# Will this change to a Trainium2 kernel pass its check?

The kernel runs 3 model parts in a row (gemma, jetmoe, whisper) on the 8 cores of one Trainium2 chip. It is written with Tile and Bass and kept as a source tree under src/, which a build step joins into one file. The check builds it, runs it in the instruction-level simulator with the race detector on, and compares the outputs with a reference. The source before the change passes.

## The change

~~~diff
--- a/src/gemma/config.py
+++ b/src/gemma/config.py
@@ -7,7 +7,8 @@
 COLS = D // N_CORES
 FF = 9216
 FC = FF // N_CORES
-NG = 3
+NH = FC // 128
+FIRST = 6
 EPS = 1e-6
 ROOT_D = 1.0 / 48.0
 CAP = 50.0
--- a/src/gemma/down.py
+++ b/src/gemma/down.py
@@ -3,12 +3,12 @@
 from src.common.matmul import accumulate, scaled_sum
 from src.common.norms import square_sum
 from src.common.types import ALU, P, SP
-from src.gemma.config import COLS, D, NG, ROOT_D
+from src.gemma.config import COLS, D, FIRST, NH, ROOT_D
 from src.gemma.oproj import scale
-ORDER = [(r, g, j) for some in (range(6), (6, 7)) for g in range(NG) for r in some for j in range(3)]
+ORDER = [(r, n) for some in (range(6), (6, 7)) for n in range(NH) for r in some]
 def down(k, t):
     nc, y = k.nc, k.map.bank("y2", [P, COLS], turn=t)
-    pairs = [(k.hid[t, g][:, r, j, :], k.w_down[9 * r + 3 * g + j]) for r, g, j in ORDER]
+    pairs = [(k.hid[t, n // FIRST][:, r, n % FIRST, :], k.w_down[NH * r + n]) for r, n in ORDER]
     half = len(pairs) // 2
     k.half_product = accumulate(nc, y[:], pairs[:half], last=False)
     yield
--- a/src/gemma/loads.py
+++ b/src/gemma/loads.py
@@ -1,7 +1,7 @@
 import concourse.bass as bass
 from src.common.stream import Load, as_row, by_partition, by_tile, in_steps, whole
 from src.common.types import N_CORES, P
-from src.gemma.config import COLS, D
+from src.gemma.config import COLS, D, FC, FIRST
 def load_gain(k):
     k.stream.aside(k.nc.scalar, [(k.ga_raw[:], by_partition(k.ins["g_a"]))])
 def load_columns(k):
@@ -28,21 +28,24 @@
     wo = in_steps(k.wo, by_tile(ins["w_o"]), 2)
     loads = [x(0), x(1), wk, Load([k.rot_raw], tables), wv, x(2), x(3)]
     loads += [Load([k.g2_raw, k.gm_raw, k.gr_raw], small), wq, wo]
-    names = ("w_gate", "w_up")
-    loads += [*(main_rows(k, name, 0, 2) for name in names), *(rest(k, name) for name in names)]
+    loads += [main_rows(k, "w_gate", 0, 1), rest(k, "w_gate")]
     k.stream.section("gemma_first", loads, window=[(8, 8)])
-def main_rows(k, name, g, step):
-    w = k.w_all[name, g]
+def main_rows(k, name, part, step):
+    w, cols = k.w_main[name, part], (slice(0, P * FIRST), slice(P * FIRST, FC))[part]
     dst = w[:].rearrange("p (R j) c -> p R j c", j=2)
-    src = k.ins[name].rearrange("(R q) c -> R q c", q=COLS)[:, 0:256, 384 * g : 384 * (g + 1)]
+    src = k.ins[name].rearrange("(R q) c -> R q c", q=COLS)[:, 0:256, cols]
     src = src.rearrange("R (p j) c -> p R j c", j=2)
     cuts = [(slice(r, r + step), j) for r in range(0, N_CORES, step) for j in range(2)]
     return Load([w], [(dst[:, rs, j, :], src[:, rs, j, :]) for rs, j in cuts])
-def load_gate_up(k, g, after):
-    k.map.free(f"w{g}")
+def load_first_up(k, after):
+    k.map.free("w1")
+    k.w_main["w_up", 0] = k.map.tile("w1", "w_up0", [P, 16, P * FIRST])
+    k.stream.section("gemma_up", [main_rows(k, "w_up", 0, 4), rest(k, "w_up")], after=after)
+def load_others(k):
+    k.map.free("w2")
     for name in ("w_gate", "w_up"):
-        k.w_all[name, g] = k.map.tile(f"w{g}", f"{name}{g}", [P, 16, 384])
-    k.stream.section(f"gemma_gate_up{g}", [main_rows(k, name, g, 8) for name in ("w_gate", "w_up")], after=after)
+        k.w_main[name, 1] = k.map.tile("w2", f"{name}1", [P, 16, FC - P * FIRST])
+    k.stream.section("gemma_others", [main_rows(k, name, 1, 8) for name in ("w_gate", "w_up")])
 def load_down(k, region, count, old=None):
     k.map.free(old or region)
     rows = k.ins["w_down"].rearrange("(n i p) c -> n p i c", p=P, i=2)
--- a/src/gemma/mlp.py
+++ b/src/gemma/mlp.py
@@ -1,48 +1,63 @@
 from src.common.exchange import slots
 from src.common.matmul import accumulate
-from src.common.steps import critical, gated
-from src.common.types import AF, P
-from src.gemma.config import KD
+from src.common.steps import critical, gated, step
+from src.common.types import AF, ALU, P
+from src.gemma.config import FIRST, KD, NH
 NAMES = ("w_gate", "w_up")
-def hidden_pairs(k, name, g, t, j):
-    f = P * (3 * g + j)
-    w = k.w_all[name, g][:, :, P * j : P * j + P]
+def hidden_pairs(k, name, n, t):
+    part = n // FIRST
+    at, f = P * (n - FIRST * part), P * n
+    w = k.w_main[name, part][:, :, at : at + P]
     main = [(w[:, kk, :], k.h_main[t][:, kk, :]) for kk in range(16)]
     return main + [(k.w_rest[name][:, kk - 16, f : f + P], k.h_rest[t][:, kk - 16, :]) for kk in range(16, KD)]
+def halves(phase):
+    if phase < 2:
+        return [(NAMES[phase], range(0, 3)), (NAMES[phase], range(3, FIRST))]
+    return [(name, range(FIRST, NH)) for name in NAMES]
 def spread_scale(k, t):
     return k.r2[:, t : t + 1, :].to_broadcast([P, 3, P])
-def gate_up(k, g, t, n):
-    nc, i = k.nc, n % 2
-    ps = {name: k.map.bank(name, [P, 3, P], turn=n) for name in NAMES}
-    for m in range(6):
-        name, j = NAMES[m // 3], m % 3
-        accumulate(nc, ps[name][:, j, :], hidden_pairs(k, name, g, t, j))
+def first_gate(k, t):
+    nc, products = k.nc, []
+    banks = [k.map.bank(name, [P, 3, P], turn=t) for name in NAMES]
+    for ps, (name, tiles) in zip(banks, halves(0)):
+        products += [(ps[:, j, :], name, n) for j, n in enumerate(tiles)]
+    for m, (out, name, n) in enumerate(products):
+        accumulate(nc, out, hidden_pairs(k, name, n, t))
         if m % 2:
             yield
-    r2, h = spread_scale(k, t), k.hid_mine[n % len(k.hid_mine)]
-    scratch = k.gate[:], k.gelu[i][:], k.up[i][:]
-    gated(nc, AF.Gelu_apprx_tanh, h[:], ps["w_gate"][:], ps["w_up"][:], r2, scratch)
-def gate_up_pipeline(k, g, t, n):
-    nc, i, (pe, dve, act) = k.nc, n % 2, k.sems.steps()
-    ps = {name: k.map.bank(name + "_section", [P, 3, P], turn=n) for name in NAMES}
-    gelu, up, h = k.gelu[i], k.up[i], k.hid_mine[n % len(k.hid_mine)]
-    read = [*(k.w_all[name, g] for name in NAMES), *k.w_rest.values(), k.h_main[t], k.h_rest[t]]
-    done = {
-        (pe, 2): read,
-        (dve, 1): [ps["w_gate"]],
-        (dve, 2): [ps["w_up"], k.r2],
-        (act, 1): [k.gate],
-        (dve, 3): [gelu, up, h],
-    }
-    r2 = spread_scale(k, t)
-    with critical(k, f"gate_up{n}", done):
-        for name in NAMES:
-            for j in range(3):
-                last = accumulate(nc, ps[name][:, j, :], hidden_pairs(k, name, g, t, j))
+    for h, ps in enumerate(banks):
+        nc.vector.tensor_tensor(out=k.gate[h][:], in0=ps[:], in1=spread_scale(k, t), op=ALU.mult)
+        out = k.first_gelu[t][:, 3 * h : 3 * h + 3, :]
+        nc.scalar.activation(out=out, in_=k.gate[h][:], func=AF.Gelu_apprx_tanh)
+def unit(k, phase, t, i):
+    nc, (pe, dve, act) = k.nc, k.sems.steps()
+    ps = [k.map.bank(name + "_section", [P, 3, P], turn=i) for name in NAMES]
+    gelu, up, gate = k.gelu[i % 2], k.up[i % 2], k.gate[0]
+    h, r2, first = k.hid_mine[i % len(k.hid_mine)], spread_scale(k, t), k.first_gelu[t]
+    names = {name for name, _ in halves(phase)}
+    read = [*(k.w_main[name, phase // 2] for name in names), *(k.w_rest[name] for name in names), k.h_main[t], k.h_rest[t]]
+    done = {(pe, 2): read}
+    if phase == 1:
+        done |= {(dve, 1): [ps[0]], (dve, 3): [ps[1], k.r2], (dve, 4): [up, h, first]}
+    else:
+        done |= {(dve, 1): [ps[0]], (dve, 2): [ps[1], k.r2], (act, 1): [gate], (dve, 3): [gelu, up, h]}
+    with critical(k, f"gate_up{phase}{t}", done):
+        for bank, (name, tiles) in zip(ps, halves(phase)):
+            for j, n in enumerate(tiles):
+                last = accumulate(nc, bank[:, j, :], hidden_pairs(k, name, n, t))
             last.then_inc(pe, 1)
-        scratch = k.gate[:], gelu[:], up[:]
-        gated(nc, AF.Gelu_apprx_tanh, h[:], ps["w_gate"][:], ps["w_up"][:], r2, scratch, (pe, dve, act))
-def send_hidden(k, g, t, n):
-    src = k.hid_mine[n % len(k.hid_mine)]
-    k.ex_hid.everyone(k.hid[t, g][:], src[:], **slots(2)).wait()
+        if phase == 2:
+            scratch = gate[:], gelu[:], up[:]
+            gated(nc, AF.Gelu_apprx_tanh, h[:, 0 : NH - FIRST, :], ps[0][:], ps[1][:], r2, scratch, (pe, dve, act))
+            return
+        for half, bank in enumerate(ps):
+            at = slice(3 * half, 3 * half + 3)
+            scale = dict(out=up[:], in0=bank[:], in1=r2, op=ALU.mult)
+            step(nc.vector, [(pe, half + 1), (dve, 2 * half)], lambda: nc.vector.tensor_tensor(**scale), dve)
+            product = dict(out=h[:, at, :], in0=up[:], in1=first[:, at, :], op=ALU.mult)
+            step(nc.vector, [(dve, 2 * half + 1)], lambda: nc.vector.tensor_tensor(**product), dve)
+def send_hidden(k, phase, t, i):
+    landing = k.hid[t, phase - 1]
+    src = k.hid_mine[i % len(k.hid_mine)][:, 0 : landing.shape[2], :]
+    k.ex_hid.everyone(landing[:], src, **slots(2)).wait()
 
--- a/src/gemma/order_attention.py
+++ b/src/gemma/order_attention.py
@@ -2,7 +2,7 @@
 from src.common.types import ACT, DVE, P
 from src.gemma.attention import attend, make_mask
 from src.gemma.config import KD, NT
-from src.gemma.loads import load_attention, load_columns, load_gain, load_gate_up
+from src.gemma.loads import load_attention, load_columns, load_first_up, load_gain
 from src.gemma.oproj import mlp_input, output_projection, residual, share
 from src.gemma.plan import open_early, place_attention, place_loads, place_mlp
 from src.gemma.qkv import (
@@ -99,7 +99,7 @@
     run(o3, 1)
     share(k, 0, "x")
     mlp_input(k, 1)
-    load_gate_up(k, 1, k.last_x1T)
+    load_first_up(k, k.last_x1T)
     run(o3)
 def attention_half(k):
     for part in (begin, project, attention, output):
--- a/src/gemma/order_mlp.py
+++ b/src/gemma/order_mlp.py
@@ -1,15 +1,16 @@
 from src.common.order import run
 from src.gemma.config import NT
 from src.gemma.down import down, output_columns
-from src.gemma.loads import load_down, load_gate_up
-from src.gemma.mlp import gate_up, gate_up_pipeline, send_hidden
+from src.gemma.loads import load_down, load_others
+from src.gemma.mlp import first_gate, send_hidden, unit
 from src.gemma.oproj import mlp_input, mlp_scale, residual, share
-from src.gemma.plan import place_hidden
+from src.gemma.plan import place_gelu, place_hidden
 def first_units(k):
     k.hid = {}
     place_hidden(k, range(3))
+    place_gelu(k)
     s0, s1, s2, s3 = (mlp_scale(k, t) for t in range(NT))
-    u0, u1, u2, u3 = (gate_up(k, 0, t, t) for t in range(NT))
+    u0, u1, u2, u3 = (first_gate(k, t) for t in range(NT))
     share(k, 3, "y")
     share(k, 1, "x")
     run(u0, 1)
@@ -34,31 +35,27 @@
     run(s2, 1)
     place_hidden(k, (3,))
     k.ex.settle()
-    k.ex_hid = k.net.open(k.hid.values(), sends=12, lanes=5)
-    load_gate_up(k, 2, None)
-    load_down(k, "wo", 8)
-    send_hidden(k, 0, 0, 0)
-    send_hidden(k, 0, 1, 1)
+    k.ex_hid = k.net.open(k.hid.values(), sends=8, lanes=3)
+    load_others(k)
     run(u3, 1)
     run(s2)
     run(u2)
-    send_hidden(k, 0, 2, 2)
     run(u3, 1)
     run(s3, 1)
     run(u3, 1)
     run(s3)
     run(u3)
-    send_hidden(k, 0, 3, 3)
-def other_units(k, g):
-    if g == 1:
+def other_units(k, phase):
+    if phase == 1:
         load_down(k, "w0", 21)
     for t in range(NT):
-        n = NT * g + t
-        if n >= len(k.hid_mine):
-            k.ex_hid.release(k.hid_mine[n % len(k.hid_mine)])
-        gate_up_pipeline(k, g, t, n)
-        send_hidden(k, g, t, n)
-    if g == 1:
+        i = NT * (phase - 1) + t
+        if i >= len(k.hid_mine):
+            k.ex_hid.release(k.hid_mine[i % len(k.hid_mine)])
+        unit(k, phase, t, i)
+        send_hidden(k, phase, t, i)
+    if phase == 1:
+        load_down(k, "wo", 8)
         load_down(k, "w1_down", 7, "w1")
 def down_tile(k, t, between=None):
     steps = down(k, t)
--- a/src/gemma/plan.py
+++ b/src/gemma/plan.py
@@ -1,6 +1,6 @@
 from src.common.arena import Space
 from src.common.types import F32, N_CORES, P
-from src.gemma.config import COLS, D, FC, HD, KD, NG, NT, T
+from src.gemma.config import COLS, D, FC, FIRST, HD, KD, NH, NT, T
 def place_loads(k):
     m: Space = k.map
     k.ga_raw = m.tile("work", "ga_raw", [P, KD])
@@ -14,10 +14,8 @@
     k.g2_raw = m.tile("w1", "g2_raw", [1, 2, COLS])
     k.gm_raw = m.tile("work", "gm_raw", [P, 2])
     k.gr_raw = m.tile("work", "gr_raw", [16, 2])
-    k.w_all, k.w_rest, k.w_down = {}, {}, []
-    for name in ("w_gate", "w_up"):
-        k.w_rest[name] = m.tile("wr", f"{name}_rest", [P, 2, FC])
-        k.w_all[name, 0] = m.tile("w0", f"{name}0", [P, 16, 384])
+    k.w_main, k.w_down = {("w_gate", 0): m.tile("w0", "w_gate0", [P, 16, P * FIRST])}, []
+    k.w_rest = {name: m.tile("wr", f"{name}_rest", [P, 2, FC]) for name in ("w_gate", "w_up")}
 def place_attention(k):
     m = k.map
     k.xT = [m.tile("hid1", f"xT{u}", [P, KD, 256]) for u in range(2)]
@@ -56,17 +54,22 @@
     k.x1T = [(m.tile("work", f"x1T{t}", [P, 2, P]), m.tile("work", f"x1r{t}", [16, 2, P])) for t in range(NT)]
     k.r2 = m.tile("work", "r2", [P, NT, P], F32)
     k.diag = m.tile("work", "diag", [P, P], F32)
-    k.gate = m.tile("work", "gate", [P, 3, P], F32)
+    k.gate = [m.tile("work", "gate0", [P, 3, P], F32)]
     k.gelu = [m.tile("work", f"gelu{i}", [P, 3, P]) for i in range(2)]
     k.up = [m.tile("work", f"up{i}", [P, 3, P]) for i in range(2)]
-    k.hid_mine = [m.tile("work", f"hid_mine{i}", [P, 3, P]) for i in range(5)]
+    k.hid_mine = [m.tile("work", f"hid_mine{i}", [P, FIRST, P]) for i in range(3)]
 def open_early(k):
     landing = [*k.k_raw, *k.v, *k.mixT, *k.rows.values(), *k.h_main, *k.h_rest]
     k.ex = k.net.open(landing, sends=24, lanes=6)
 def place_hidden(k, tiles):
     for t in tiles:
         k.map.free(f"hid{t}")
-        k.hid.update({(t, g): k.map.tile(f"hid{t}", f"hid{t}{g}", [P, N_CORES, 3, P]) for g in range(NG)})
+        for part, n in enumerate((FIRST, NH - FIRST)):
+            k.hid[t, part] = k.map.tile(f"hid{t}", f"hid{t}{part}", [P, N_CORES, n, P])
+def place_gelu(k):
+    k.map.free("wo")
+    k.first_gelu = [k.map.tile("wo", f"first_gelu{t}", [P, FIRST, P]) for t in range(NT)]
+    k.gate.append(k.map.tile("wo", "gate1", [P, 3, P], F32))
 def place_output(k):
     m = k.map
     m.free("h2", "w2", "wr")
~~~

## Review

The change reshapes the gate and up weights, the hidden exchange and the load order. Which tiles share the regions w0, w1, w2, wo, wr, work and hid0 to hid3 in src/gemma/plan.py before the change?

~~~text
$ cat -n src/gemma/plan.py | sed -n '1,77p'
1	from src.common.arena import Space
2	from src.common.types import F32, N_CORES, P
3	from src.gemma.config import COLS, D, FC, HD, KD, NG, NT, T
4	def place_loads(k):
5	    m: Space = k.map
6	    k.ga_raw = m.tile("work", "ga_raw", [P, KD])
7	    k.rot_raw = m.tile("w1", "rot_raw", [P, 2, NT, P])
8	    k.x = [m.tile("hid0", f"x{t}", [P, D]) for t in range(NT)]
9	    k.wq = m.tile("hid2", "wq", [P, KD, HD])
10	    k.wk = m.tile("hid2", "wk", [P, KD, P])
11	    k.wv = m.tile("hid2", "wv", [P, KD, P])
12	    k.wo = m.tile("wo", "wo", [P, 16, COLS])
13	    k.xs = m.tile("work", "xs", [P, NT, COLS])
14	    k.g2_raw = m.tile("w1", "g2_raw", [1, 2, COLS])
15	    k.gm_raw = m.tile("work", "gm_raw", [P, 2])
16	    k.gr_raw = m.tile("work", "gr_raw", [16, 2])
17	    k.w_all, k.w_rest, k.w_down = {}, {}, []
18	    for name in ("w_gate", "w_up"):
19	        k.w_rest[name] = m.tile("wr", f"{name}_rest", [P, 2, FC])
20	        k.w_all[name, 0] = m.tile("w0", f"{name}0", [P, 16, 384])
21	def place_attention(k):
22	    m = k.map
23	    k.xT = [m.tile("hid1", f"xT{u}", [P, KD, 256]) for u in range(2)]
24	    k.mixT = [m.tile("hid3", f"mixT{t}", [P, N_CORES, 2, P]) for t in range(NT)]
25	    k.cs = m.tile("w1", "cs", [P, 3, T])
26	    k.rot = m.tile("w1", "rot", [P, 2, NT, P])
27	    k.k_mine = [m.tile("w2", f"k_mine{u}", [P, 256]) for u in range(2)]
28	    k.v_mine = [m.tile("w2", f"v_mine{u}", [P, 2, P]) for u in range(2)]
29	    k.k_raw = [m.tile("w1", f"k_raw{u}", [P, 2, 256]) for u in range(2)]
30	    k.kT = [m.tile("w1", f"kT{u}", [P, 2, 256]) for u in range(2)]
31	    k.v = [m.tile("w1", f"v{u}", [P, 2, 2, P]) for u in range(2)]
32	    k.tmp_k = [m.tile("w1", f"tmp_k{i}", [P, 2, 256]) for i in range(2)]
33	    k.tmp_q = [m.tile("w1", f"tmp_q{i}", [P, 2, P]) for i in range(2)]
34	    k.q_raw = [m.tile("w1", f"q_raw{i}", [P, 2, P]) for i in range(2)]
35	    k.qT = [m.tile("w2", f"qT{t}", [P, 2, P]) for t in range(NT)]
36	    k.mix = [m.tile("w2", f"mix{t}", [P, 2, P]) for t in range(NT)]
37	    k.att = [
38	        m.tiles("w2", [(f"th{i}", [P, 384], F32), (f"p{i}", [P, 384]), (f"pT{i}", [P, 384])])
39	        | m.tiles("work", [(f"st{i}", [P, 8], F32)])
40	        for i in range(2)
41	    ]
42	    k.yg = [m.tile("w2", f"yg{t}", [P, COLS], F32) for t in range(NT)]
43	    k.junk = m.tile("keep", "junk", [P, COLS])
44	    k.junk_x = m.tile("w2", "junk_x", [P, D])
45	    k.sx, k.sx_eps, k.ra = (m.tile("work", name, [P, NT], F32) for name in ("sx", "sx_eps", "ra"))
46	def place_mlp(k):
47	    m = k.map
48	    k.h_main = [m.tile("h2", f"h_main{t}", [P, 16, P]) for t in range(NT)]
49	    k.h_rest = [m.tile("h2", f"h_rest{t}", [P, 2, P]) for t in range(NT)]
50	    k.row = {n: m.tile("work", f"row_{n}", [P, P]) for n in "yx"}
51	    k.rows = {n: m.tile("work", f"rows_{n}", [P, P]) for n in "yx"}
52	    k.parts = {n: [m.tile("work", f"parts_{n}{t}", [P, 2]) for t in range(NT)] for n in "yx"}
53	    k.mine = [m.tile("keep", f"mine{t}", [P, 8], F32) for t in range(NT)]
54	    k.r = [m.tile("keep", f"roots{t}", [P, 8], F32) for t in range(NT)]
55	    k.x1 = m.tile("keep", "x1_mine", [P, NT, COLS])
56	    k.x1T = [(m.tile("work", f"x1T{t}", [P, 2, P]), m.tile("work", f"x1r{t}", [16, 2, P])) for t in range(NT)]
57	    k.r2 = m.tile("work", "r2", [P, NT, P], F32)
58	    k.diag = m.tile("work", "diag", [P, P], F32)
59	    k.gate = m.tile("work", "gate", [P, 3, P], F32)
60	    k.gelu = [m.tile("work", f"gelu{i}", [P, 3, P]) for i in range(2)]
61	    k.up = [m.tile("work", f"up{i}", [P, 3, P]) for i in range(2)]
62	    k.hid_mine = [m.tile("work", f"hid_mine{i}", [P, 3, P]) for i in range(5)]
63	def open_early(k):
64	    landing = [*k.k_raw, *k.v, *k.mixT, *k.rows.values(), *k.h_main, *k.h_rest]
65	    k.ex = k.net.open(landing, sends=24, lanes=6)
66	def place_hidden(k, tiles):
67	    for t in tiles:
68	        k.map.free(f"hid{t}")
69	        k.hid.update({(t, g): k.map.tile(f"hid{t}", f"hid{t}{g}", [P, N_CORES, 3, P]) for g in range(NG)})
70	def place_output(k):
71	    m = k.map
72	    m.free("h2", "w2", "wr")
73	    k.y2 = [m.tile("mine", f"y2_{i}", [P, COLS], F32) for i in range(2)]
74	    k.row["z"], k.rows["z"] = (m.tile("mine", name, [P, P]) for name in ("row_z", "rows_z"))
75	    k.parts["z"] = [m.tile("mine", f"parts_z{t}", [P, 2]) for t in range(NT)]
76	    k.out_all = [m.tile("rows", f"out{t}", [P, N_CORES, COLS]) for t in range(NT)]
77	    k.ex_out = k.net.open([k.rows["z"], *k.out_all], sends=8, lanes=8)
~~~

src/common/arena.py likely holds the Space class that src/gemma/plan.py imports according to the change. How does a region get its bytes, and what do tile, free and bank do?

~~~text
$ cat -n src/common/arena.py | sed -n '1,52p'
1	from src.common.plan import BANKS, BANK_BYTES, N_BANKS, PLAN, SBUF_BYTES
2	from src.common.types import BF16, F32, I32
3	_BYTES = {BF16: 2, F32: 4, I32: 4}
4	_ALIGN = 32
5	def bytes_of(shape, dtype):
6	    size = _BYTES[dtype]
7	    for n in shape[1:]:
8	        size *= n
9	    return -(-size // _ALIGN) * _ALIGN
10	class Arena:
11	    def __init__(self, sbuf, psum):
12	        self.sbuf, self.psum = sbuf, psum
13	        self.claims = {}
14	        self.names = set()
15	        self.bank_tiles = 0
16	    def claim(self, layer, region):
17	        key = layer, region
18	        if key not in self.claims:
19	            start, size = PLAN[layer][region]
20	            assert start % _ALIGN == 0 and start + size <= SBUF_BYTES, key
21	            for other, (lo, hi, _) in self.claims.items():
22	                assert start + size <= lo or hi <= start, f"{key} lies on {other}, which is not free"
23	            self.claims[key] = [start, start + size, 0]
24	        return self.claims[key]
25	    def tile(self, layer, region, name, shape, dtype):
26	        claim, size = self.claim(layer, region), bytes_of(shape, dtype)
27	        start, end, used = claim
28	        assert start + used + size <= end, f"{layer} {region}: no room for {name}, {used} + {size} of {end - start}"
29	        assert (layer, name) not in self.names, f"two tiles of {layer} are named {name}"
30	        self.names.add((layer, name))
31	        claim[2] += size
32	        return self.sbuf.tile(list(shape), dtype, name=f"{layer}_{name}", offset=start + used)
33	    def bank(self, layer, bank, shape, dtype, name):
34	        assert 0 <= bank and bank + -(-bytes_of(shape, dtype) // BANK_BYTES) <= N_BANKS
35	        self.bank_tiles += 1
36	        return self.psum.tile(list(shape), dtype, name=f"{layer}_{name}_{self.bank_tiles}", offset=bank * BANK_BYTES)
37	class Space:
38	    def __init__(self, arena, layer):
39	        self.arena, self.layer = arena, layer
40	    def tile(self, region, name, shape, dtype=BF16):
41	        return self.arena.tile(self.layer, region, name, shape, dtype)
42	    def tiles(self, region, specs):
43	        return {name: self.tile(region, name, *spec) for name, *spec in specs}
44	    def free(self, *regions):
45	        for region in regions:
46	            del self.arena.claims[self.layer, region]
47	    def banks(self, what):
48	        return BANKS[self.layer][what]
49	    def bank(self, what, shape, dtype=F32, turn=0):
50	        bank = BANKS[self.layer].get(what, what)
51	        bank = bank[turn % len(bank)] if isinstance(bank, tuple) else bank
52	        return self.arena.bank(self.layer, bank, shape, dtype, what)
~~~

The arena.py lines showed that free only removes the claim. How do the steps in src/gemma/order_mlp.py stand before the change, and which regions do they free and when?

~~~text
$ cat -n src/gemma/order_mlp.py | sed -n '1,80p'
1	from src.common.order import run
2	from src.gemma.config import NT
3	from src.gemma.down import down, output_columns
4	from src.gemma.loads import load_down, load_gate_up
5	from src.gemma.mlp import gate_up, gate_up_pipeline, send_hidden
6	from src.gemma.oproj import mlp_input, mlp_scale, residual, share
7	from src.gemma.plan import place_hidden
8	def first_units(k):
9	    k.hid = {}
10	    place_hidden(k, range(3))
11	    s0, s1, s2, s3 = (mlp_scale(k, t) for t in range(NT))
12	    u0, u1, u2, u3 = (gate_up(k, 0, t, t) for t in range(NT))
13	    share(k, 3, "y")
14	    share(k, 1, "x")
15	    run(u0, 1)
16	    residual(k, 2)
17	    run(u0, 1)
18	    share(k, 2, "x")
19	    mlp_input(k, 2)
20	    run(s0, 1)
21	    run(u0, 1)
22	    residual(k, 3)
23	    run(s0)
24	    run(u0)
25	    run(u1, 1)
26	    share(k, 3, "x")
27	    mlp_input(k, 3)
28	    run(u1, 1)
29	    run(s1, 1)
30	    run(u1, 1)
31	    run(s1)
32	    run(u1)
33	    run(u2, 3)
34	    run(s2, 1)
35	    place_hidden(k, (3,))
36	    k.ex.settle()
37	    k.ex_hid = k.net.open(k.hid.values(), sends=12, lanes=5)
38	    load_gate_up(k, 2, None)
39	    load_down(k, "wo", 8)
40	    send_hidden(k, 0, 0, 0)
41	    send_hidden(k, 0, 1, 1)
42	    run(u3, 1)
43	    run(s2)
44	    run(u2)
45	    send_hidden(k, 0, 2, 2)
46	    run(u3, 1)
47	    run(s3, 1)
48	    run(u3, 1)
49	    run(s3)
50	    run(u3)
51	    send_hidden(k, 0, 3, 3)
52	def other_units(k, g):
53	    if g == 1:
54	        load_down(k, "w0", 21)
55	    for t in range(NT):
56	        n = NT * g + t
57	        if n >= len(k.hid_mine):
58	            k.ex_hid.release(k.hid_mine[n % len(k.hid_mine)])
59	        gate_up_pipeline(k, g, t, n)
60	        send_hidden(k, g, t, n)
61	    if g == 1:
62	        load_down(k, "w1_down", 7, "w1")
63	def down_tile(k, t, between=None):
64	    steps = down(k, t)
65	    run(steps, 1)
66	    if t:
67	        share(k, t - 1, "z")
68	    if t == 3:
69	        output_columns(k, 1)
70	    if between:
71	        between()
72	    run(steps, 1)
73	    if t == 2:
74	        output_columns(k, 0)
75	    run(steps)
76	    if t == 0:
77	        k.ex_hid.settle()
78	        k.ex.settle()
79	        k.map.free("work")
80	    k.map.free(f"hid{t}")
~~~

arena.py showed that a claim is bounded by PLAN, which it imports from src/common/plan.py, and that claim in line 22 asserts against other live claims. PLAN sizes are not yet shown, and order_mlp.py lines 52 to 62 free w0 in phase one and w1 after it. Which byte ranges do the gemma regions have?

~~~text
$ cat -n src/common/plan.py | sed -n '1,80p'
1	SBUF_BYTES = 212_832
2	BANK_BYTES = 2048
3	N_BANKS = 8
4	def _stack(base, sizes):
5	    spans = {}
6	    for name, size in sizes.items():
7	        spans[name] = (base, size)
8	        base += size
9	    return spans
10	def _end(spans, name):
11	    return sum(spans[name])
12	_GEMMA = _stack(
13	    0,
14	    {
15	        "hid0": 18432,
16	        "hid1": 18432,
17	        "hid2": 18432,
18	        "hid3": 18432,
19	        "wo": 9216,
20	        "h2": 18432,
21	        "wr": 9216,
22	        "w0": 24576,
23	        "w1": 24576,
24	        "w2": 24576,
25	        "work": 22400,
26	        "keep": 4288,
27	        "gates": 256,
28	    },
29	)
30	_ALL = {"const": (_end(_GEMMA, "gates"), 1568)}
31	_GEMMA["w1_down"] = (_GEMMA["w1"][0], 8064)
32	_GEMMA["rows"] = (_GEMMA["w2"][0], 18432)
33	_GEMMA["mine"] = (_end(_GEMMA, "rows"), 4736)
34	def _slots(*places):
35	    spans = [(_GEMMA[name][0] + offset + 8192 * i, 8192) for name, offset, count in places for i in range(count)]
36	    return {f"slot{i}": span for i, span in enumerate(spans)}
37	_JETMOE = {
38	    **_slots(("w1", 8064, 2), ("wr", 0, 1), ("hid0", 0, 2), ("hid1", 0, 2), ("hid2", 0, 2), ("hid3", 0, 2)),
39	    "shared": (_GEMMA["work"][0], 16896),
40	    "early": (_GEMMA["work"][0] + 16896, 5504),
41	    "gates": _GEMMA["gates"],
42	    "route": (_GEMMA["h2"][0], 4512),
43	    "hidden": (_GEMMA["h2"][0], 3200),
44	    "zeros": (_GEMMA["wr"][0] + 8192, 1024),
45	    "hs_all": (_GEMMA["hid3"][0] + 16384, 11264),
46	    "arrive": (_GEMMA["h2"][0], 8192),
47	    "near": (_GEMMA["h2"][0] + 8192, 10240),
48	    "xT": (_GEMMA["w0"][0], 16384),
49	    "routed": (_GEMMA["w0"][0], 16384),
50	    "rows": (_GEMMA["w0"][0] + 16384, 16256),
51	    "sg": (_GEMMA["rows"][0], 14784),
52	    "temp": (_GEMMA["mine"][0], 3584),
53	    "keep": _GEMMA["keep"],
54	    "send": (_GEMMA["work"][0], 8192),
55	    "dense_a": (_GEMMA["hid3"][0] + 16384, 11264),
56	    "dense_b": (_GEMMA["rows"][0], 11264),
57	    "dense_w": (_GEMMA["h2"][0], 18432),
58	}
59	def _on(name, offset, size):
60	    return (_JETMOE[name][0] + offset, size)
61	_WHISPER = {
62	    "x": (_end(_JETMOE, "temp"), 2560),
63	    "load1": _on("sg", 0, 18432),
64	    "load2": _on("hs_all", 0, 11264),
65	    "load3": _on("shared", 8192, 8704),
66	    "keep": _on("keep", 0, 4288),
67	    "temp": _on("temp", 0, 3584),
68	    "w_mid": _on("slot5", 0, 18432),
69	    "w_up": _on("slot7", 0, 18432),
70	    "w_down": _on("slot3", 0, 18432),
71	    "memT": _on("slot9", 0, 16384),
72	    "kv": _on("routed", 0, 16384),
73	    "land": _on("slot0", 0, 16384),
74	    "small": _on("slot2", 0, 8192),
75	    "residual": _on("early", 0, 5504),
76	    "late1": _on("rows", 0, 12288),
77	    "residual2": _on("rows", 12288, 3968),
78	    "late2": _on("arrive", 0, 8192),
79	}
80	PLAN = {"all": _ALL, "gemma": _GEMMA, "jetmoe": _JETMOE, "whisper": _WHISPER}
~~~

Against the order_mlp.py lines, the change moves hidden sends to the later units and reorders the down loads around them. What do critical, gated and step in src/common/steps.py signal and await, against which the new counts in unit must fit?

~~~text
$ cat -n src/common/steps.py | sed -n '1,19p'
1	from src.common.types import ALU, as_ap
2	def critical(k, name, done):
3	    return k.tc.tile_critical(name=name, done={key: [as_ap(tile) for tile in tiles] for key, tiles in done.items()})
4	def step(engine, waits, issue, raises=None):
5	    for sem, value in waits:
6	        engine.wait_ge(sem, value)
7	    done = issue()
8	    return done if raises is None else done.then_inc(raises, 1)
9	def gated(nc, func, out, gate, up, scale, scratch, sems=None):
10	    scaled, active, other = scratch
11	    pe, dve, act = sems or (None, None, None)
12	    def behind(*waits):
13	        return waits if sems else ()
14	    def multiply(waits, dst, a, b):
15	        step(nc.vector, waits, lambda: nc.vector.tensor_tensor(out=dst, in0=a, in1=b, op=ALU.mult), dve)
16	    multiply(behind((pe, 1)), scaled, gate, scale)
17	    step(nc.scalar, behind((dve, 1)), lambda: nc.scalar.activation(out=active, in_=scaled, func=func), act)
18	    multiply(behind((pe, 2)), other, up, scale)
19	    multiply(behind((act, 1), (dve, 2)), out, active, other)
~~~

The change opens the network with eight sends and three lanes where it had twelve and five. Which counts, slots and lanes does src/common/exchange.py keep?

~~~text
$ cat -n src/common/exchange.py | sed -n '1,80p'
1	import concourse.bass as bass
2	from concourse.kernels.custom_comms import collective
3	from src.common.topology import Topology
4	from src.common.types import ALL, ALU, POOL, as_ap
5	RING = 42
6	EVERY_PAIR = 16
7	def _dims(n):
8	    return " ".join("abcd"[:n])
9	def slots(n):
10	    return dict(repeat=f"R p {_dims(n)} -> S p R {_dims(n)}")
11	def stacked(n):
12	    return dict(repeat=f"R p {_dims(n)} -> S (R p) {_dims(n)}")
13	def dealt(n):
14	    return dict(rearrange=f"R (S p) {_dims(n)} -> S (R p) {_dims(n)}")
15	class Arrival:
16	    def __init__(self, block, slot, count, landing):
17	        self.block, self.slot, self.count, self.landing = block, slot, count, landing
18	    def wait(self):
19	        self.block.cc.wait_inc(self.slot, self.count, acquire=self.landing)
20	class Exchange:
21	    STREAMS = 4
22	    def __init__(self, tc):
23	        self.tc, self.nc = tc, tc.nc
24	        self.topology = Topology(tc)
25	        self.opened = 0
26	    def open(self, outs, sends, lanes, ledger=False):
27	        block = Block(self, f"stream{self.opened % self.STREAMS}", outs, sends, lanes, ledger, first=not self.opened)
28	        self.opened += 1
29	        return block
30	    def sum_to_owners(self, parts, mine):
31	        collective(self.tc, "ReduceScatter", ALU.add, ALL, ins=[parts], outs=[mine])
32	class Block:
33	    def __init__(self, net, stream, outs, sends, lanes, ledger, first):
34	        self.net, self.nc, self.ledger = net, net.nc, ledger
35	        n = RING if first else sends + lanes
36	        self.block = net.tc.collective(
37	            replica_groups=ALL, shared_outs=[as_ap(o) for o in outs], sems=n, stream=stream
38	        )
39	        self.cc = self.block.__enter__()
40	        slots = list(self.cc.sems)[n - sends - lanes :]
41	        self.arrivals, self.lanes = slots[:sends], slots[sends:]
42	        self.unread = []
43	        self.unread_by_root = []
44	    @property
45	    def last_send(self):
46	        return self.cc.last_trigger
47	    def _sent(self):
48	        if self.block is not None:
49	            self.block.__exit__(None, None, None)
50	            self.block = None
51	    def _lane(self):
52	        if self.ledger:
53	            return self.lanes[0]
54	        lane = self.lanes.pop(0)
55	        self.lanes.append(lane)
56	        while any(u[0] is lane for u in self.unread):
57	            self._settle_oldest()
58	        return lane
59	    def everyone(self, dst, src, tracked=False, **pattern):
60	        slot, how = self.arrivals.pop(0), {}
61	        if not tracked:
62	            lane = how["local_sem"] = self._lane()
63	            self.unread.append((lane, self.nc.gpsimd.remote_dma_broadcast_local_sem_inc, [src]))
64	        count = self.cc.remote_dma_broadcast_einops(dst, src, remote_sem=slot, **how, **pattern)
65	        self._sent()
66	        return Arrival(self, slot, count, [dst])
67	    def both(self, piece):
68	        return self.swap(lambda parity: [(flip, [piece(parity)]) for flip in (1, 0)])
69	    def swap(self, moves):
70	        slot, lane, topology = self.arrivals.pop(0), self._lane(), self.net.topology
71	        for arm, rank in topology.arms(POOL):
72	            chosen, transfers = moves(rank % 2), []
73	            for n, (flip, pieces) in enumerate(chosen):
74	                peer = topology.peer(arm, rank ^ flip).pa
75	                to = [([src], [bass.Dst(dst, rid=peer.rid, pnc=peer.pnc, write_sem=slot.sem)]) for dst, src in pieces]
76	                mask = topology.share(arm, rank ^ flip, n, len(chosen))
77	                copy = dict(pieces=to, alu_op=bass.HOSTGEN_ALU_COPY)
78	                transfers.append(bass.RemoteDMATransfer(dma_engine_mask=mask, **copy))
79	            self.cc.remote_dma_fused(transfers, local_sem=lane)
80	        every = [piece for parity in range(2) for _, pieces in moves(parity) for piece in pieces]
~~~

The change also splits and moves the sections of the stream, whose loads come from src/common/stream.py. In which order and on which queues does the stream issue loads, and what do after and window mean?

~~~text
$ cat -n src/common/stream.py | sed -n '1,68p'
1	from dataclasses import dataclass
2	from src.common.order import start_after
3	from src.common.steps import critical
4	from src.common.types import P
5	N_SEMS = 24
6	@dataclass
7	class Load:
8	    tiles: list
9	    pieces: list
10	def by_partition(ap):
11	    rest = " ".join("abc"[: len(ap.shape) - 1])
12	    return ap.rearrange(f"(p k) {rest} -> p k {rest}", p=P)
13	def by_tile(ap):
14	    rest = " ".join("abc"[: len(ap.shape) - 1])
15	    return ap.rearrange(f"(t p) {rest} -> p t {rest}", p=P)
16	def as_row(ap):
17	    return ap.rearrange("(o n) -> o n", o=1)
18	def in_steps(tile, src, step):
19	    return Load([tile], [(tile[:, i : i + step], src[:, i : i + step]) for i in range(0, tile.shape[1], step)])
20	def whole(tile, src):
21	    return Load([tile], [(tile[:], src)])
22	class Stream:
23	    def __init__(self, tc, sems):
24	        self.tc, self.nc, self.sems = tc, tc.nc, sems
25	        self.turns = sems.many("load", N_SEMS)
26	        self.began = sems.one("stream_began")
27	        self.turn = 0
28	    def _listed(self, load, counts, done):
29	        for dst, src in load.pieces:
30	            sem = self.turns[self.turn % N_SEMS]
31	            self.turn += 1
32	            counts[sem] = counts.get(sem, 0) + 16
33	            done.setdefault((sem, counts[sem]), []).extend(load.tiles)
34	            yield sem, counts[sem], dst, src
35	    def section(self, name, loads, after=None, window=()):
36	        counts, done, queue = {}, {}, []
37	        for load in loads:
38	            if isinstance(load, Load):
39	                queue.extend(self._listed(load, counts, done))
40	            else:
41	                done.setdefault((self.began, 1), []).extend(load.listed())
42	                queue.append(load)
43	        sync, landed = self.nc.sync, []
44	        with critical(self, name, done) as section:
45	            if after is not None:
46	                start_after(self.tc, section, after)
47	            if (self.began, 1) in done:
48	                sync.nop().then_inc(self.began, 1)
49	            for item in queue:
50	                if not isinstance(item, tuple):
51	                    item.load(sync)
52	                    continue
53	                sem, value, dst, src = item
54	                in_flight = [n for first, n in window if len(landed) >= max(first, n)]
55	                if in_flight:
56	                    sync.wait_ge(*landed[-in_flight[-1]])
57	                if len(landed) >= N_SEMS:
58	                    sync.wait_ge(*landed[-N_SEMS])
59	                sync.dma_start(out=dst, in_=src).then_inc(sem, 16)
60	                landed.append((sem, value))
61	    def behind(self, pieces, earlier):
62	        for n, (dst, src) in enumerate(pieces):
63	            load = self.nc.sync.dma_start(out=dst, in_=src)
64	            if n == 0:
65	                start_after(self.tc, load.ins, earlier)
66	    def aside(self, engine, pieces):
67	        for dst, src in pieces:
68	            engine.dma_start(out=dst, in_=src)
~~~

exchange.py lines 47 to 67 showed that an untracked send notes its source slice as unread and closes the collective block at the first send. How do release and settle match a tile with the noted sources, now that the source is a slice?

~~~text
$ cat -n src/common/exchange.py | sed -n '80,115p'
80	        every = [piece for parity in range(2) for _, pieces in moves(parity) for piece in pieces]
81	        self._sent()
82	        self.unread.append((lane, EVERY_PAIR, [src for _, src in every]))
83	        return Arrival(self, slot, EVERY_PAIR, [dst for dst, _ in every])
84	    def root(self, place, src, landing, tracked=False):
85	        slot, lane, topology = self.arrivals.pop(0), None if tracked else self._lane(), self.net.topology
86	        self.unread_by_root += [] if tracked else [(lane, src)]
87	        for arm, rank in topology.arms(POOL):
88	            if not rank:
89	                self.cc.wait_inc(slot, topology.root_increments, acquire=landing)
90	                continue
91	            root, mask = topology.peer(arm, 0).pa, topology.engines(arm, 0)
92	            how = {} if tracked else {"local_sem": lane}
93	            self.cc.remote_dma(
94	                place(rank), src, remote_sem=slot, pid=root.pnc, routing_id=root.rid, dma_engine_mask=mask, **how
95	            )
96	        self._sent()
97	    def settle_root(self):
98	        for arm, rank in self.net.topology.arms(POOL):
99	            if rank:
100	                count = self.net.topology.engines(arm, 0).bit_count()
101	                for sent_on, source in self.unread_by_root:
102	                    self.cc.wait_inc(sent_on, count, acquire_for_writing=[source])
103	    def _settle_oldest(self):
104	        lane, count, sources = self.unread.pop(0)
105	        self.cc.wait_inc(lane, count, acquire_for_writing=sources, block_collective=True)
106	    def release(self, tile):
107	        name = tile[:].tensor.name
108	        while any(src.tensor.name == name for u in self.unread for src in u[2]):
109	            self._settle_oldest()
110	    def settle(self):
111	        if self.ledger:
112	            total, sources = sum(u[1] for u in self.unread), [src for u in self.unread for src in u[2]]
113	            self.unread = [(self.lanes[0], total, sources)]
114	        while self.unread:
115	            self._settle_oldest()
~~~

release compares tensor names, so a slice still matches hid_mine. stream.py showed counts that begin at zero in each section on 24 turning semaphores, and a window wait. Still open is what load_down and the rest loads write. Which pieces do load_down, rest and load_columns in src/gemma/loads.py issue, and how many per section for the turning semaphores?

~~~text
$ cat -n src/gemma/loads.py | sed -n '1,55p'
1	import concourse.bass as bass
2	from src.common.stream import Load, as_row, by_partition, by_tile, in_steps, whole
3	from src.common.types import N_CORES, P
4	from src.gemma.config import COLS, D
5	def load_gain(k):
6	    k.stream.aside(k.nc.scalar, [(k.ga_raw[:], by_partition(k.ins["g_a"]))])
7	def load_columns(k):
8	    mine = bass.ds(k.index.on(k.nc.scalar) * COLS, COLS)
9	    k.stream.aside(k.nc.scalar, [(k.xs[:], by_tile(k.ins["x"])[:, :, mine])])
10	def rest(k, which):
11	    w, pieces = k.w_rest[which], []
12	    for r in range(N_CORES):
13	        rows = k.ins[which][COLS * r + 256 : COLS * (r + 1), :].rearrange("(i j) c -> i j c", j=2)
14	        pieces += [(w[16 * r : 16 * r + 16, j, :], rows[:, j, :]) for j in range(2)]
15	    return Load([w], pieces)
16	def load_attention(k):
17	    ins = k.ins
18	    def by_row(tile, name, step):
19	        return in_steps(tile, by_partition(ins[name]), step)
20	    def x(t):
21	        rows = ins["x"][P * t : P * t + P, :]
22	        return Load([k.x[t]], [(k.x[t][:, c : c + 768], rows[:, c : c + 768]) for c in range(0, D, 768)])
23	    tables = [(k.rot_raw[:, i], by_tile(ins[name])) for i, name in enumerate(("cos", "sin"))]
24	    small = [(k.g2_raw[:, i], as_row(ins[name])) for i, name in enumerate(("g_a2", "g_m2"))]
25	    small.append((k.gm_raw[:], by_partition(ins["g_m"][0:256])))
26	    small.append((k.gr_raw[:], ins["g_m"][256:288].rearrange("(i j) -> i j", j=2)))
27	    wk, wv, wq = by_row(k.wk, "w_k", 6), by_row(k.wv, "w_v", 6), by_row(k.wq, "w_q", 6)
28	    wo = in_steps(k.wo, by_tile(ins["w_o"]), 2)
29	    loads = [x(0), x(1), wk, Load([k.rot_raw], tables), wv, x(2), x(3)]
30	    loads += [Load([k.g2_raw, k.gm_raw, k.gr_raw], small), wq, wo]
31	    names = ("w_gate", "w_up")
32	    loads += [*(main_rows(k, name, 0, 2) for name in names), *(rest(k, name) for name in names)]
33	    k.stream.section("gemma_first", loads, window=[(8, 8)])
34	def main_rows(k, name, g, step):
35	    w = k.w_all[name, g]
36	    dst = w[:].rearrange("p (R j) c -> p R j c", j=2)
37	    src = k.ins[name].rearrange("(R q) c -> R q c", q=COLS)[:, 0:256, 384 * g : 384 * (g + 1)]
38	    src = src.rearrange("R (p j) c -> p R j c", j=2)
39	    cuts = [(slice(r, r + step), j) for r in range(0, N_CORES, step) for j in range(2)]
40	    return Load([w], [(dst[:, rs, j, :], src[:, rs, j, :]) for rs, j in cuts])
41	def load_gate_up(k, g, after):
42	    k.map.free(f"w{g}")
43	    for name in ("w_gate", "w_up"):
44	        k.w_all[name, g] = k.map.tile(f"w{g}", f"{name}{g}", [P, 16, 384])
45	    k.stream.section(f"gemma_gate_up{g}", [main_rows(k, name, g, 8) for name in ("w_gate", "w_up")], after=after)
46	def load_down(k, region, count, old=None):
47	    k.map.free(old or region)
48	    rows = k.ins["w_down"].rearrange("(n i p) c -> n p i c", p=P, i=2)
49	    loads = []
50	    for _ in range(count):
51	        n = len(k.w_down) // 2
52	        w = k.map.tile(region, f"w_down{n}", [P, 2, COLS])
53	        k.w_down += [w[:, 0, :], w[:, 1, :]]
54	        loads.append(whole(w, rows[n]))
55	    k.stream.section(f"gemma_down{len(k.w_down)}", loads)
~~~

loads.py showed the rest pieces as sixteen and load_down as one section of count pieces. steps.py lines 2 and 3 showed that critical hands its done map to tile_critical in the library, and in unit, half zero gives wait_ge of dve at zero. Which docs pages explain done, collective blocks and sections inside them?

~~~text
$ grep -rnE 'tile_critical|done=|tc\.collective|wait_ge|acquire_for_writing|block_collective' docs
(library or docs, not printed)
~~~

The docs grep pointed to 02-tile.md lines 118 to 162, where waits of listed semaphores are shifted by the count at entry. What exactly must done list, and what do the instructions of a section wait for?

~~~text
$ cat -n docs/trainium-docs/programming-models/02-tile.md | sed -n '80,159p'
(library or docs, not printed)
~~~

02-tile.md lines 147 to 159 explained that listed counts add up over sections and that body instructions wait for earlier work on their tensors. Region work is not summed yet. Which complete list of lines in src/gemma names work?

~~~text
$ grep -rnE '"work"|def steps|return \[|return \(|return tuple|region, |def make_gain|def make_row_gain|self\.step|steps_' src/gemma
src/gemma/order_mlp.py:79:        k.map.free("work")
src/gemma/order_attention.py:27:    k.ga = make_gain(k, "work", "ga", k.ga_raw[:], [P, KD])
src/gemma/order_attention.py:55:    k.g_a2 = make_row_gain(k, "work", "g_a2", 0)
src/gemma/order_attention.py:57:    k.gm = make_gain(k, "work", "gm", k.gm_raw[:], [P, 2])
src/gemma/order_attention.py:58:    k.gr = make_gain(k, "work", "gr", k.gr_raw[:], [16, 2])
src/gemma/plan.py:6:    k.ga_raw = m.tile("work", "ga_raw", [P, KD])
src/gemma/plan.py:13:    k.xs = m.tile("work", "xs", [P, NT, COLS])
src/gemma/plan.py:15:    k.gm_raw = m.tile("work", "gm_raw", [P, 2])
src/gemma/plan.py:16:    k.gr_raw = m.tile("work", "gr_raw", [16, 2])
src/gemma/plan.py:39:        | m.tiles("work", [(f"st{i}", [P, 8], F32)])
src/gemma/plan.py:45:    k.sx, k.sx_eps, k.ra = (m.tile("work", name, [P, NT], F32) for name in ("sx", "sx_eps", "ra"))
src/gemma/plan.py:50:    k.row = {n: m.tile("work", f"row_{n}", [P, P]) for n in "yx"}
src/gemma/plan.py:51:    k.rows = {n: m.tile("work", f"rows_{n}", [P, P]) for n in "yx"}
src/gemma/plan.py:52:    k.parts = {n: [m.tile("work", f"parts_{n}{t}", [P, 2]) for t in range(NT)] for n in "yx"}
src/gemma/plan.py:56:    k.x1T = [(m.tile("work", f"x1T{t}", [P, 2, P]), m.tile("work", f"x1r{t}", [16, 2, P])) for t in range(NT)]
src/gemma/plan.py:57:    k.r2 = m.tile("work", "r2", [P, NT, P], F32)
src/gemma/plan.py:58:    k.diag = m.tile("work", "diag", [P, P], F32)
src/gemma/plan.py:59:    k.gate = m.tile("work", "gate", [P, 3, P], F32)
src/gemma/plan.py:60:    k.gelu = [m.tile("work", f"gelu{i}", [P, 3, P]) for i in range(2)]
src/gemma/plan.py:61:    k.up = [m.tile("work", f"up{i}", [P, 3, P]) for i in range(2)]
src/gemma/plan.py:62:    k.hid_mine = [m.tile("work", f"hid_mine{i}", [P, 3, P]) for i in range(5)]
src/gemma/attention.py:8:    k.mask = k.map.tile("work", "mask", [P, 3, P])
src/gemma/loads.py:46:def load_down(k, region, count, old=None):
src/gemma/loads.py:52:        w = k.map.tile(region, f"w_down{n}", [P, 2, COLS])
src/gemma/qkv.py:8:def make_gain(k, region, name, raw, shape):
src/gemma/qkv.py:9:    gain = k.map.tile(region, name, shape, F32)
src/gemma/qkv.py:12:def make_row_gain(k, region, name, i):
src/gemma/qkv.py:15:    return make_gain(k, region, name, ps[:], [P, COLS])
~~~

With these lines the whole of region work can be summed. Open is the hidden collective, which now encloses a compute section before its first send. Does the changed kernel run clean and match the reference?

## Verdict

1. The change computes gate tiles 0 to 5 first, up tiles 0 to 5 in phase one, both for tiles 6 to 8 in phase two.
2. Memory: hid takes 12288 + 6144 = 18432 of 18432 bytes; six-tile weights take 24576 of 24576. In wo, 4 x 1536 + 1536 = 7680 fits 9216. The listed work tiles with three hid_mine sum to 21824 of 22400. arena.py line 22 guards overlap.
3. wo is reloaded after phase one; done lists first_gelu at dve 4, so the loads wait. Likewise w_up0 is listed at pe 2 before w1_down.
4. Counts: phase one adds pe 2 and dve 4, phase two pe 2, dve 3 and act 1, each equal to its largest listed value. 02-tile.md line 157 adds the entry count to waits, so dve at zero is harmless. Waits order up between its two uses.
5. hid_mine: release compares tensor names (exchange.py line 108), so slices match; three lanes turn with three tiles, and eight arrivals serve eight sends.
6. down reads w_down[9r + n]; load_down numbers by list length, so the new region order keeps rows right.
7. Open: the collective now encloses compute and one unit section before its first send, and larger broadcasts have no limit read. Sections on sync stood inside before, so a block is unlikely. The kernel likely passes.

Forecast: passes.

## The check

~~~text
tile_stack_gemma_jetmoe_whisper_b.py: 50 modules, 3280 lines
Relative error of output 0 in the simulator: 7.878e-03
Relative error of output 1 in the simulator: 8.922e-03
Relative error of output 2 in the simulator: 1.004e-02
1 passed
~~~

## What the pass rests on

The check passed, so the open points on the enclosed section and larger broadcasts did not fire. lib/concourse/tile.py likely says how the sources of sends are ordered. What does a writer of a send's source wait for if no wait on its lane comes first?

~~~text
$ cat -n lib/concourse/tile.py | sed -n '600,668p'
(library or docs, not printed)
~~~

exchange.py line 105 settles a send by wait_inc with acquire_for_writing. How does that wait order a later write to a source, and does the library refuse a write that comes before the wait?

~~~text
$ cat -n lib/concourse/tile.py | sed -n '728,807p'
(library or docs, not printed)
~~~

The two library parts bear on the release before one of the three hid_mine tiles is reused. Which rules does the race detector follow for a DMA read that no semaphore orders with a later write?

~~~text
$ grep -rnE 'class .*Race|RaceCondition\(|vector.?clock|happens.?before' lib/concourse
(library or docs, not printed)
~~~

race_detector.pyi line 41 names RaceCondition but showed no rule on order, so that stays open; tile.py lines 632 to 645 said Tile leaves the completion of sends with local_sem to the kernel. Does dropping the release before each reused hid_mine let the detector see an unordered write?

The release in other_units lets the change keep three hid_mine tiles for eight sends. From unit 3 on it makes the writes of unit i into its hid_mine tile wait, through wait_inc with acquire_for_writing, until the send of unit i minus 3 has read that tile. Sends carry local_sem, so Tile does not track their completion. Without the release, the lane wait in everyone is traced only after the unit's writes. The vector products of unit 3 should then overwrite hid_mine0 with nothing ordering them behind the DMA reads of send 0, which is a data race.

~~~diff
--- a/src/gemma/order_mlp.py
+++ b/src/gemma/order_mlp.py
@@ -50,8 +50,6 @@
         load_down(k, "w0", 21)
     for t in range(NT):
         i = NT * (phase - 1) + t
-        if i >= len(k.hid_mine):
-            k.ex_hid.release(k.hid_mine[i % len(k.hid_mine)])
         unit(k, phase, t, i)
         send_hidden(k, phase, t, i)
     if phase == 1:
~~~

The build should succeed, and the run likely stops with RaceCondition between a vector write to gemma_hid_mine0 in the fourth unit of phase one and the remote DMA read of the first hidden send.

~~~text
tile_stack_gemma_jetmoe_whisper_b.py: 50 modules, 3278 lines
E   concourse.bass_interp.WorkerRaceCondition: Worker process crashed during simulation: 3 (exit code 1), 5 (exit code 1), 6 (exit code 1), 7 (exit code 1), 8 (exit code 1)
E   Worker 3 raised bass_rust.RaceCondition: Single-core race (core 2)
E   READ(gemma_hid_mine0_212) without proper synchronization with prior op WRITE(gemma_hid_mine0_212) which is DVE instruction #148, but this READ is only synchronized with DVE instructions through #138.
E   Prior Instruction I-2918 : DVE TensorTensor wait:S[Activation_88]>=67 out=[dt.bfloat16@gemma_hid_mine0_212_set:[[768, 128], [1, 384]]] in=[dt.bfloat16@gemma_up1_211_set:[[384, 128], [1, 384]], dt.bfloat16@gemma_first_gelu3_1770_set:[[768, 128], [1, 384]]] op=AluOpType.mult  update:S[step_dve]++1 layer=timed_kernel
E   Current Instruction I-2544 :  PL RemoteDMABroadcastHostgenTriggerAnt wait:S[monotonic_254]>=R[Pool_monotonic_254_cnt] out=[dt.bfloat16@gemma_hid00_1761_set:[[6144, 128], [1, 6144]]] in=[dt.bfloat16@gemma_hid_mine0_212_set:[[768, 128], [1, 768]]] contiguous_bytes=1536 remote_sem=126 remote_sem_name=collective_0_88 local_sem_update=SyncUpdate(sync_type='semaphore', id=134, ant_name='collective_8_88', update_mode='sem-add-imm', update_value=16, update_reg=None) src_stride_d=0 src_stride_i=262144 src_stride_j=0 dst_stride_s=1536 dst_stride_i=262144 dst_stride_j=0 dim_i=128 dim_j=1 dst_shared=False cce=0 cce_dtype=0 replica_group_size=8 port_peer_only=False  layer=timed_kernel
E   Prior WRITE AP: PhysicalAccessPattern(ap=[[768, 128], [1, 384]], offset=0, dtype=dt.bfloat16, dynamic_ap_info=None, memref='gemma_hid_mine0_212', memsetref='gemma_hid_mine0_212_set', shape_register=None, bass_ap=None)
E   Current READ AP: PhysicalAccessPattern(ap=[[768, 128], [1, 768]], offset=0, dtype=dt.bfloat16, dynamic_ap_info=None, memref='gemma_hid_mine0_212', memsetref='gemma_hid_mine0_212_set', shape_register=None, bass_ap=None)
E   Shadow view of prior WRITE:1236
E   Shadow view of current READ:1388
E   Prior Instruction Traceback:
E     File "test_sim_stack_gemma_jetmoe_whisper_b.py", line 1161, in test_tile_stack_gemma_jetmoe_whisper_b
E       _rtest()
E     File "test_sim_stack_gemma_jetmoe_whisper_b.py", line 867, in test_tile_stack_gemma_jetmoe_whisper_b
E       _ret = tile_stack_gemma_jetmoe_whisper_b_kernel(tc, ins, outs)
E     File "src/main.py:17, in tile_stack_gemma_jetmoe_whisper_b_kernel
E       schedule__run_program(*layers)
E     File "src/schedule.py:123, in schedule__run_program
E       schedule__gemma(g, j)
E     File "src/schedule.py:34, in schedule__gemma
E       gemma_order_mlp__other_units(g, 1)
E     File "src/gemma/order_mlp.py:53, in gemma_order_mlp__other_units
E       gemma_mlp__unit(k, phase, t, i)
E     File "src/gemma/mlp.py:58, in gemma_mlp__unit
E       common_steps__step(nc.vector, [(dve, 2 * half + 1)], lambda: nc.vector.tensor_tensor(**product), dve)
E     File "src/common/steps.py:7, in common_steps__step
E       done = issue()
E     File "src/gemma/mlp.py:58, in <lambda>
E       common_steps__step(nc.vector, [(dve, 2 * half + 1)], lambda: nc.vector.tensor_tensor(**product), dve)
E   Current Instruction Traceback:
E     File "test_sim_stack_gemma_jetmoe_whisper_b.py", line 1161, in test_tile_stack_gemma_jetmoe_whisper_b
E       _rtest()
E     File "test_sim_stack_gemma_jetmoe_whisper_b.py", line 867, in test_tile_stack_gemma_jetmoe_whisper_b
E       _ret = tile_stack_gemma_jetmoe_whisper_b_kernel(tc, ins, outs)
E     File "src/main.py:17, in tile_stack_gemma_jetmoe_whisper_b_kernel
E       schedule__run_program(*layers)
E     File "src/schedule.py:123, in schedule__run_program
E       schedule__gemma(g, j)
E     File "src/schedule.py:34, in schedule__gemma
E       gemma_order_mlp__other_units(g, 1)
E     File "src/gemma/order_mlp.py:54, in gemma_order_mlp__other_units
...
E     File "concourse/bass.py", line 830, in remote_dma_broadcast_einops
E   caused by RuntimeError: in instruction I-2544: OpDebugInfo(OpDebugInfoData { op_name: None, tensorizer_id: None, filename: Some("tile_stack_gemma_jetmoe_whisper_b.py"), lineno: Some(351), bass_funcname: Some("common_exchange__Block.everyone"), kernel_name: Some("test_tile_stack_gemma_jetmoe_whisper_b:timed_kernel"), 
E   (The other workers' errors are in this exception's `raised`, and on stderr.)
1 failed
~~~

## Why

In src/gemma/order_mlp.py, other_units calls k.ex_hid.release before a unit reuses one of the three hid_mine tiles. In src/common/exchange.py, release settles noted sends through wait_inc with acquire_for_writing until none names that tile. The changed kernel passed with this call. With only the call and its condition removed, the build finished and the run stopped with RaceCondition: a DVE product of the fourth unit in phase one (it reads first_gelu3) wrote gemma_hid_mine0, unordered with the read of that tile by the send into gemma_hid00. The runs do not isolate the larger tiles, the new section counts or the load order.

Reusing a hid_mine tile held where release came before the unit that rewrote it, with five tiles before the change and three after it, and failed with three where release was taken away.

Read before the verdict: src/gemma/plan.py:1-77, src/common/arena.py:1-52, src/gemma/order_mlp.py:1-80, src/common/plan.py:1-80, src/common/steps.py:1-19, src/common/exchange.py:1-80, src/common/stream.py:1-68, src/common/exchange.py:80-115, src/gemma/loads.py:1-55, docs/trainium-docs/programming-models/02-tile.md:80-159.
